# Will this change to a Trainium2 kernel pass its check?

The kernel runs 3 model parts in a row (whispe, codegen350, persimmon) on the 8 cores of one Trainium2 chip. It is written with Tile and Bass and kept as a source tree under src/, which a build step joins into one file. The check builds it, runs it in the instruction-level simulator with the race detector on, and compares the outputs with a reference. The source before the change passes.

## The change

~~~diff
--- a/src/common/attention.py
+++ b/src/common/attention.py
@@ -38,7 +38,7 @@
             for i in range(2):
                 out = rows[:, h, i * PARTS : (i + 1) * PARTS]
                 k.nc.tensor.matmul(out, lhsT=self.nmax[c][:, h, i : i + 1], rhs=k.consts.ident[:], start=True, stop=True)
-        k.nc.vector.tensor_copy(out=self.q[HEAD : HEAD + 1, :, at], in_=rows)
+        k.nc.scalar.copy(out=self.q[HEAD : HEAD + 1, :, at], in_=rows)
     def weights(self, c, h, pair):
         k, nc = self.k, self.k.nc
         ps = k.banks.f32(f"{self.tag}_st", self._next("st"))
--- a/src/schedule.py
+++ b/src/schedule.py
@@ -42,9 +42,9 @@
     for one in (w_qkv.load, w_out.load, w_hand.load, c_norm.load, c_hand.load, p_finish.load):
         one(k, group)
     k.nc.scalar.preload_act_table_set(EXP_SET)
-    k.stream.run(w_plan.LOADS)
+    k.stream.run(w_plan.LOADS[:3])
     k.stream.small(k.nc.sync, group)
-    k.stream.run(c_plan.LOADS)
+    k.stream.run(w_plan.LOADS[3:] + c_plan.LOADS)
     for one in (w_up.load, c_up.load, p_up.load):
         one(k)
     w_attend.prepare(k)
--- a/src/whispe/attend.py
+++ b/src/whispe/attend.py
@@ -17,7 +17,7 @@
     view = side.rearrange("p (s j t) -> p j s t", s=8, t=16)
     j = 2 * c if lead else 0
     return view[:, j : j + 2]
-def send(k, rows, n):
+def send(k, rows):
     src = k["w.mix"][:, 8 * rows.start : 8 * rows.stop]
     k.exchange.scatter(mixed(k, rows.start, rows.stop), src, "R p (S c) -> S p R c")
 def emitter(k, c):
@@ -27,33 +27,28 @@
             out=own, in0=mixed_rows.rearrange(split, s=8, t=16), in1=rec.rearrange(split, s=8, t=16), op=ALU.mult
         )
     return emit
-def scores(a, c):
-    for i in (2 * c, 2 * c + 1):
-        for h in range(2):
-            a.scores(i, h)
-            yield
+ORDER = """
+    s00 s01 v0 s02 v1 s03 v2 s10 m0 f00 s11 f01 v3 s12 f02 v4 s13 f03 v5 f04 f05
+    m1 f10 s20 f11 s21 a0 f12 s22 f13 s23 f14 f15 a1 lead
+    m2 f20 f21 f22 f23 f24 f25 a2 trail
+"""
 def run(k):
     a = k["w.att"]
     k.take("w.mix")
-    ahead = [scores(a, c) for c in range(3)]
-    for n, _ in enumerate(ahead[0]):
-        if n:
-            qkv.values(k, n - 1, 3 + n)
-    fills = [(h, pair) for pair in range(3) for h in range(2)]
-    def some(c, which):
-        for h, pair in fills[which]:
-            a.weights(c, h, pair)
-            if c < 2:
-                next(ahead[c + 1], None)
-    a.max_row(0)
-    some(0, slice(0, 2))
-    for c in range(3):
-        some(c, slice(2, 6))
-        if c < 2:
-            a.max_row(c + 1)
-            some(c + 1, slice(0, 2))
-        a.values(c, emitter(k, c))
-        if c == 1:
-            send(k, LEAD, 64)
-    send(k, TRAIL, 32)
+    for step in ORDER.split():
+        kind, (c, n) = step[0], (int(step[1]), int(step[-1])) if step[1].isdigit() else (0, 0)
+        if step == "lead":
+            send(k, LEAD)
+        elif step == "trail":
+            send(k, TRAIL)
+        elif kind == "s":
+            a.scores(2 * c + n // 2, n % 2)
+        elif kind == "v":
+            qkv.values(k, n, 3 + n % 3)
+        elif kind == "m":
+            a.max_row(c)
+        elif kind == "f":
+            a.weights(c, n % 2, n // 2)
+        else:
+            a.values(c, emitter(k, c))
 
--- a/src/whispe/qkv.py
+++ b/src/whispe/qkv.py
@@ -25,16 +25,14 @@
                 nc.scalar.activation(out=out[:64, h, cols], in_=ps[rows], func=ACT.Identity, bias=b[rows, :])
             else:
                 nc.vector.tensor_scalar(out=out[:64, h, cols], in0=ps[rows], scalar1=b[rows, :], scalar2=None, op0=ALU.add)
-def values(k, third, bank):
+def values(k, i, bank):
     nc, v, h = k.nc, k["w.v"], k["w.h"]
     ps = k.banks.f32("w_v", bank)
-    for n in range(2):
-        i, out = 2 * third + n, ps[:, 0, n * PARTS : (n + 1) * PARTS]
-        add_row(k, out, "w.bv", slice(0, PARTS), start=True, stop=False)
-        for kb in range(8):
-            nc.tensor.matmul(out, lhsT=h[:, kb, i * PARTS : (i + 1) * PARTS], rhs=k["w.wv"][:, kb, :], start=False, stop=kb == 7)
-    got = ps[:, 0, : 2 * PARTS].rearrange("p (i n) -> p i n", i=2)
-    at = slice(2 * third, 2 * third + 2)
-    nc.scalar.copy(out=v[:, 0, at, :64], in_=got[:, :, :64])
-    nc.scalar.copy(out=v[:, 1, at, 64:], in_=got[:, :, 64:])
+    out = ps[:, 0, :PARTS]
+    add_row(k, out, "w.bv", slice(0, PARTS), start=True, stop=False)
+    for kb in range(8):
+        nc.tensor.matmul(out, lhsT=h[:, kb, i * PARTS : (i + 1) * PARTS], rhs=k["w.wv"][:, kb, :], start=False, stop=kb == 7)
+    for head in range(2):
+        at = slice(64 * head, 64 * head + 64)
+        nc.scalar.copy(out=v[:, head, i, at], in_=out[:, at])
 
~~~

## Review

The diff replaces the generator-driven order in run() of src/whispe/attend.py with an ORDER string and drops the parameter n of send. What does the whole file before the change hold: the tiles used, and the order of calls in run()?

~~~text
$ cat -n src/whispe/attend.py | sed -n '1,62p'
1	from src.common.attention import Attention
2	from src.common.landing import mixed
3	from src.common.types import ALU
4	from src.whispe import qkv
5	from src.whispe.config import LEAD, TOKENS, TRAIL
6	BANKS = {"s": (0, 2), "st": (4, 5), "av": 6, "row": 7}
7	def prepare(k):
8	    for x in "qkv":
9	        k.take(f"w.{x}")
10	    k.take("w.p")
11	    k.live["w.att"] = Attention(k, "w", TOKENS, False, BANKS)
12	    k["w.att"].prepare()
13	def owners(k, c):
14	    lead = c < 2
15	    n = 64 if lead else 32
16	    side = k["w.mix"][:, : 8 * 64] if lead else k["w.mix"][:, 8 * 64 :]
17	    view = side.rearrange("p (s j t) -> p j s t", s=8, t=16)
18	    j = 2 * c if lead else 0
19	    return view[:, j : j + 2]
20	def send(k, rows, n):
21	    src = k["w.mix"][:, 8 * rows.start : 8 * rows.stop]
22	    k.exchange.scatter(mixed(k, rows.start, rows.stop), src, "R p (S c) -> S p R c")
23	def emitter(k, c):
24	    def emit(h, mixed_rows, rec):
25	        own, split = owners(k, c)[64 * h : 64 * h + 64], "p (j s t) -> p j s t"
26	        k.nc.vector.tensor_tensor(
27	            out=own, in0=mixed_rows.rearrange(split, s=8, t=16), in1=rec.rearrange(split, s=8, t=16), op=ALU.mult
28	        )
29	    return emit
30	def scores(a, c):
31	    for i in (2 * c, 2 * c + 1):
32	        for h in range(2):
33	            a.scores(i, h)
34	            yield
35	def run(k):
36	    a = k["w.att"]
37	    k.take("w.mix")
38	    ahead = [scores(a, c) for c in range(3)]
39	    for n, _ in enumerate(ahead[0]):
40	        if n:
41	            qkv.values(k, n - 1, 3 + n)
42	    fills = [(h, pair) for pair in range(3) for h in range(2)]
43	    def some(c, which):
44	        for h, pair in fills[which]:
45	            a.weights(c, h, pair)
46	            if c < 2:
47	                next(ahead[c + 1], None)
48	    a.max_row(0)
49	    some(0, slice(0, 2))
50	    for c in range(3):
51	        some(c, slice(2, 6))
52	        if c < 2:
53	            a.max_row(c + 1)
54	            some(c + 1, slice(0, 2))
55	        a.values(c, emitter(k, c))
56	        if c == 1:
57	            send(k, LEAD, 64)
58	    send(k, TRAIL, 32)
~~~

run() before the change calls qkv.values with banks 4, 5 and 6, since n runs 1 to 3 in 3 + n. The new ORDER gives 3 + n % 3, so banks 3, 4 and 5, while line 6 names s (0, 2), st (4, 5), av 6, row 7. Hazards so far: bank 3 shared with a score tile, v4 and v5 interleaved with weights on banks 4 and 5, order of max_row. What do the Attention methods allocate and read?

~~~text
$ cat -n src/common/attention.py | sed -n '1,80p'
1	from src.common.types import ACT, ALU, AXIS, BF16, F32, PARTS
2	HEAD = 64
3	SCALE = 0.125
4	CHUNK = 256
5	class Attention:
6	    def __init__(self, k, tag, tokens, causal, banks):
7	        self.k, self.tag, self.tokens, self.causal, self.banks = k, tag, tokens, causal, dict(banks)
8	        self.q, self.kk, self.v, self.p = (k[f"{tag}.{x}"] for x in "qkvp")
9	        self.wide = 2 if tokens > 512 else 1
10	        self.turns = {"s": 0, "st": 0}
11	        self.nmax = {}
12	    def _next(self, ring):
13	        at = self.turns[ring]
14	        self.turns[ring] += 1
15	        return self.banks[ring][at % len(self.banks[ring])]
16	    def keys(self, c):
17	        return 2 * c + 2 if self.causal else self.tokens // PARTS
18	    def scores(self, i, h):
19	        k, nc = self.k, self.k.nc
20	        c, n = i // 2, self.tokens // self.wide
21	        if c not in self.nmax:
22	            self.nmax[c] = k.small.tile([PARTS, 2, 2], BF16, name=f"{self.tag}_nmax{c}", bufs=1)
23	        ps = k.banks.f32(f"{self.tag}_s", self._next("s"), self.wide)
24	        tile = slice(i * PARTS, (i + 1) * PARTS)
25	        live = min(n, PARTS * (i + 1)) if self.causal else n
26	        for b in range(self.wide):
27	            keys = slice(b * n, b * n + live)
28	            nc.tensor.matmul(ps[:, b, :live], lhsT=self.q[:, h, tile], rhs=self.kk[:, h, keys], start=True, stop=not self.causal)
29	        if self.causal:
30	            nc.tensor.matmul(ps[:, 0, tile], lhsT=k.consts.ident[:], rhs=k["k.mask_q"][:], start=False, stop=True)
31	        out = self.nmax[c][:, h, i % 2 : i % 2 + 1]
32	        nc.vector.tensor_reduce(out=out, in_=ps[:, :, :live], axis=AXIS.XY, op=ALU.max, negate=True)
33	    def max_row(self, c):
34	        k, at = self.k, slice(c * CHUNK, (c + 1) * CHUNK)
35	        ps = k.banks.f32(f"{self.tag}_row", self.banks["row"])
36	        rows = ps[HEAD : HEAD + 1, 0, :].rearrange("p (h n) -> p h n", h=2)
37	        for h in range(2):
38	            for i in range(2):
39	                out = rows[:, h, i * PARTS : (i + 1) * PARTS]
40	                k.nc.tensor.matmul(out, lhsT=self.nmax[c][:, h, i : i + 1], rhs=k.consts.ident[:], start=True, stop=True)
41	        k.nc.vector.tensor_copy(out=self.q[HEAD : HEAD + 1, :, at], in_=rows)
42	    def weights(self, c, h, pair):
43	        k, nc = self.k, self.k.nc
44	        ps = k.banks.f32(f"{self.tag}_st", self._next("st"))
45	        for n in range(2):
46	            i = 2 * pair + n
47	            lo = PARTS if self.causal and i == 2 * c + 1 else 0
48	            masked = self.causal and i >= 2 * c
49	            tile, at = slice(i * PARTS, (i + 1) * PARTS), ps[:, 0, CHUNK * n + lo : CHUNK * (n + 1)]
50	            queries = slice(c * CHUNK + lo, (c + 1) * CHUNK)
51	            nc.tensor.matmul(at, lhsT=self.kk[:, h, tile], rhs=self.q[:, h, queries], start=True, stop=not masked)
52	            if masked:
53	                nc.tensor.matmul(at[:, :PARTS], lhsT=k.consts.ident[:], rhs=k["k.mask_k"][:], start=False, stop=True)
54	        out = self.p[:, c % 2, h, 2 * pair : 2 * pair + 2, :].rearrange("p a n -> p (a n)")
55	        cut = CHUNK + PARTS if self.causal and pair == c else None
56	        if cut:
57	            nc.scalar.activation(out=out[:, :CHUNK], in_=ps[:, 0, :CHUNK], func=ACT.Exp, scale=SCALE)
58	            nc.scalar.activation(out=out[:, cut:], in_=ps[:, 0, cut:], func=ACT.Exp, scale=SCALE)
59	        else:
60	            nc.scalar.activation(out=out, in_=ps[:, 0, :], func=ACT.Exp, scale=SCALE)
61	    def values(self, c, emit):
62	        k, nc, last = self.k, self.k.nc, self.keys(c) - 1
63	        ps = k.banks.f32(f"{self.tag}_av", self.banks["av"])
64	        out = ps[:, 0, :].rearrange("p (h n) -> p h n", h=2)
65	        rec = k.small.tile([PARTS, CHUNK], F32, name=f"{self.tag}_rec")
66	        for h in range(2):
67	            for i in range(last + 1):
68	                lo = PARTS if self.causal and i == last else 0
69	                nc.tensor.matmul(
70	                    out[:, h, lo:], lhsT=self.v[:, h, i, :], rhs=self.p[:, c % 2, h, i, lo:], start=i == 0, stop=i == last
71	                )
72	        for h in range(2):
73	            mine, other = slice(HEAD * h, HEAD * h + HEAD), slice(HEAD - HEAD * h, PARTS - HEAD * h)
74	            nc.scalar.activation(out=rec[mine, :], in_=out[other, h, :], func=ACT.Ln)
75	        nc.scalar.activation(out=rec[:], in_=rec[:], func=ACT.Exp, scale=-1.0)
76	        for h in range(2):
77	            mine = slice(HEAD * h, HEAD * h + HEAD)
78	            emit(h, out[mine, h, :], rec[mine, :])
79	    def prepare(self):
80	        nc = self.k.nc
~~~

Line 23 allocates the score tile through k.banks.f32 with width self.wide, two banks if tokens exceed 512, and lines 41 and 51 tie max_row and weights through row HEAD of q. Which module holds the banks helper, where is it instanced, and who else takes PSUM banks in src/?

~~~text
$ grep -rnE 'banks|BANKS|def f32|space="PSUM"|TOKENS =|LEAD|TRAIL' src
src/main.py:5:from src.common.banks import Banks
src/main.py:25:    with tc.sbuf_pool(name="arena", bufs=1) as sbuf, tc.sbuf_pool(name="small", bufs=2) as small, tc.psum_pool(name="banks", bufs=1) as psum:
src/schedule.py:32:LEAD, TRAIL = range(4), range(4, 6)
src/schedule.py:33:C_LEAD, C_TRAIL = range(2, 4), range(2)
src/schedule.py:75:    w_out.project(k, w.LEAD, 2)
src/schedule.py:77:    w_out.measure(k, w.LEAD)
src/schedule.py:78:    w_out.send(k, w.LEAD, 4, "e.h0", "w.hl0")
src/schedule.py:79:    w_out.keep(k, w.LEAD)
src/schedule.py:80:    w_out.project(k, w.TRAIL, 0)
src/schedule.py:82:    w_out.measure(k, w.TRAIL)
src/schedule.py:83:    w_up.start(k, w.LEAD, "e.h0", 2, 2).run()
src/schedule.py:86:    w_out.send(k, w.TRAIL, 2, "e.h1", "w.hl1")
src/schedule.py:87:    w_out.keep(k, w.TRAIL)
src/schedule.py:89:    w_down.run(k, LEAD, (0, 2, 4, 0), lambda j: behind_tile(k, j))
src/schedule.py:90:    w_up.start(k, w.TRAIL, "e.h1", 2, 4).run()
src/schedule.py:93:    w_hand.total(k, w.LEAD, LEAD, 0)
src/schedule.py:95:    w_down.run(k, TRAIL, (2, 4), lambda j: None)
src/schedule.py:98:    w_hand.store(k, w.LEAD)
src/schedule.py:106:    w_hand.to_rank0(k, w.LEAD)
src/schedule.py:107:    lead, trail = c_up.start(k, c.LEAD, 0), c_up.start(k, c.TRAIL, 2)
src/schedule.py:125:    w_hand.total(k, w.TRAIL, TRAIL, 0)
src/schedule.py:126:    w_hand.store(k, w.TRAIL)
src/schedule.py:128:    w_hand.to_rank0(k, w.TRAIL)
src/schedule.py:129:    c_hand.total(k, c.LEAD, C_LEAD, 0)
src/schedule.py:133:    c_hand.store(k, c.LEAD)
src/schedule.py:134:    c_hand.to_rank0(k, c.LEAD)
src/schedule.py:136:    c_hand.total(k, c.TRAIL, C_TRAIL, 6)
src/schedule.py:137:    c_hand.store(k, c.TRAIL)
src/schedule.py:138:    c_hand.to_rank0(k, c.TRAIL)
src/schedule.py:139:    w_hand.to_output(k, w.LEAD, LEAD, k["p.arrived"])
src/schedule.py:140:    w_hand.to_output(k, w.TRAIL, TRAIL, k["p.arrived"])
src/schedule.py:141:    c_hand.to_output(k, c.LEAD, C_LEAD, k["p.arrived"])
src/schedule.py:142:    c_hand.to_output(k, c.TRAIL, C_TRAIL)
src/common/transpose.py:8:        ps = k.banks.f32(name, bank + half)
src/common/transpose.py:16:    ps = k.banks.f32("warm", bank)
src/common/kit.py:9:    banks: object
src/common/banks.py:7:    def f32(self, name, bank, count=1, parts=PARTS):
src/common/finish.py:1:from src.common.banks import WIDE
src/common/attention.py:6:    def __init__(self, k, tag, tokens, causal, banks):
src/common/attention.py:7:        self.k, self.tag, self.tokens, self.causal, self.banks = k, tag, tokens, causal, dict(banks)
(77 lines in all)
~~~

That output named src/common/banks.py, line 7, as the f32 helper and src/main.py line 25 as the psum pool. The listing stops at 40 of 77 lines, so other holders of banks are not all shown. How does f32 place a tile with count 2 at bank 2?

~~~text
$ cat -n src/common/banks.py | sed -n '1,60p'
1	from src.common.types import BF16, F32, PARTS
2	BANK = 2048
3	WIDE = 512
4	class Banks:
5	    def __init__(self, pool):
6	        self.pool = pool
7	    def f32(self, name, bank, count=1, parts=PARTS):
8	        assert 0 <= bank and bank + count <= 8
9	        return self.pool.tile([parts, count, WIDE], F32, offset=bank * BANK, name=name)
10	    def pair(self, name, bank):
11	        return [self.f32(f"{name}{n}", bank + n) for n in range(2)]
12	    def bf16(self, name, bank, shape):
13	        return self.pool.tile(list(shape), BF16, offset=bank * BANK, name=name)
~~~

The grep also showed src/schedule.py, whose hunk splits w_plan.LOADS at index 3 and puts a stream.small call between the parts. In which order do the loads, small loads and takes run there, and what stands around run() of attend?

~~~text
$ cat -n src/schedule.py | sed -n '24,88p'
24	from src.whispe import norm_in as w_norm
25	from src.whispe import out_proj as w_out
26	from src.whispe import plan as w_plan
27	from src.whispe import qkv as w_qkv
28	STAGES = (
29	    "start", "w.norm", "w.qkv", "w.values", "w.attend", "w.out", "w.up", "w.down", "w.hand", "c.norm", "w.late", "c.qkv", 
30	    "c.attend", "c.up", "c.down", "w.last", "c.hand", "p.norm", "c.late", "p.up", "p.down", "p.finish", "end",
31	)
32	LEAD, TRAIL = range(4), range(4, 6)
33	C_LEAD, C_TRAIL = range(2, 4), range(2)
34	def shards():
35	    return {**w_plan.SHARDS, **c_plan.SHARDS, **p_plan.SHARDS}
36	def buffers(tables):
37	    weights = [*w_plan.WEIGHTS, *c_plan.WEIGHTS, *p_plan.WEIGHTS]
38	    return [*tables, *landing.BUFFERS, *weights, *w_plan.WORK, *c_plan.WORK, *p_plan.WORK]
39	def load(k):
40	    group = []
41	    w_norm.load(k)
42	    for one in (w_qkv.load, w_out.load, w_hand.load, c_norm.load, c_hand.load, p_finish.load):
43	        one(k, group)
44	    k.nc.scalar.preload_act_table_set(EXP_SET)
45	    k.stream.run(w_plan.LOADS)
46	    k.stream.small(k.nc.sync, group)
47	    k.stream.run(c_plan.LOADS)
48	    for one in (w_up.load, c_up.load, p_up.load):
49	        one(k)
50	    w_attend.prepare(k)
51	    k.take_rows("w.xl", w.MINE)
52	    k.consts.late()
53	def fold_weights(k, blocks):
54	    for fb in blocks:
55	        p_fold.weights(k, fb)
56	def behind_tile(k, j):
57	    if j:
58	        w_down.send(k, 0 if j == 1 else j, j + 1)
59	    if j < 3:
60	        p_fold.weights(k, 2 + j)
61	def nothing():
62	    pass
63	def run(k):
64	    w_norm.run(k, w_qkv.Projections(k).step)
65	    k.stream.run(p_plan.UP_LOADS)
66	    k.local_rows(k["w.xl"], k.ins["whispe_x"], w.TILES)
67	    c_rotary.load(k)
68	    p_norm.load(k)
69	    w_attend.run(k)
70	    k.consts.selectors()
71	    c_rotary.tables(k)
72	    w_out.prepare(k)
73	    fold = p_fold.Fold(k, 6)
74	    fold.step(4)
75	    w_out.project(k, w.LEAD, 2)
76	    fold.step(10)
77	    w_out.measure(k, w.LEAD)
78	    w_out.send(k, w.LEAD, 4, "e.h0", "w.hl0")
79	    w_out.keep(k, w.LEAD)
80	    w_out.project(k, w.TRAIL, 0)
81	    fold.step(10)
82	    w_out.measure(k, w.TRAIL)
83	    w_up.start(k, w.LEAD, "e.h0", 2, 2).run()
84	    k.take("p.part2")
85	    fold_weights(k, range(2))
86	    w_out.send(k, w.TRAIL, 2, "e.h1", "w.hl1")
87	    w_out.keep(k, w.TRAIL)
88	    k.stream.run_behind(p_plan.DOWN_LOADS[:2], k["w.arrived0"])
~~~

Banks.f32 places a tile at bank times 2048 in one pool, so a count 2 tile at bank 2 covers bank 3. Each reader of the old tile is issued before the new tile is asked for. schedule.py lines 45 to 47 show stream.run and stream.small in sequence. What are the LOADS in w_plan, and which entries stand from index 3?

~~~text
$ cat -n src/whispe/plan.py | sed -n '1,70p'
1	from src.common.arena import Buffer
2	from src.common.stream import Load, blocked, tall, whole
3	from src.common.types import AXES, BF16
4	SHARDS = {
5	    "whispe_w_q": (None, AXES), "whispe_w_k": (None, AXES), "whispe_w_v": (None, AXES),
6	    "whispe_b_q": (AXES,), "whispe_b_k": (AXES,), "whispe_b_v": (AXES,),
7	    "whispe_w_up": (None, AXES), "whispe_b_up": (AXES,), "whispe_w_down": (AXES, None),
8	}
9	WEIGHTS = [
10	    Buffer("w.wq", (128, 8, 128), BF16, "start", "w.qkv"),
11	    Buffer("w.wk", (128, 8, 128), BF16, "start", "w.qkv"),
12	    Buffer("w.wv", (128, 8, 128), BF16, "start", "w.values"),
13	    Buffer("w.wo", (128, 8, 1024), BF16, "start", "w.out"),
14	    Buffer("w.wup", (128, 8, 512), BF16, "start", "w.late"),
15	    Buffer("w.wdn", (128, 4, 1024), BF16, "start", "w.late"),
16	]
17	WORK = [
18	    Buffer("w.x", (128, 6, 1024), BF16, "start", "w.norm"),
19	    Buffer("w.xl", (128, 1024), BF16, "start", "w.out"),
20	    Buffer("w.junk", (128, 1024), BF16, "start", "w.norm"),
21	    Buffer("w.h", (128, 8, 768), BF16, "w.norm", "w.values"),
22	    Buffer("w.q", (128, 2, 768), BF16, "start", "w.attend"),
23	    Buffer("w.k", (128, 2, 768), BF16, "start", "w.attend"),
24	    Buffer("w.v", (128, 2, 6, 128), BF16, "start", "w.attend"),
25	    Buffer("w.p", (128, 2, 2, 6, 256), BF16, "w.attend", "w.attend"),
26	    Buffer("w.mix", (128, 768), BF16, "w.attend", "w.out"),
27	    Buffer("w.hi", (128, 1024), BF16, "w.out", "w.last"),
28	    Buffer("w.lo", (128, 1024), BF16, "w.out", "w.last"),
29	    Buffer("w.z", (96, 1024), BF16, "w.out", "w.out"),
30	    Buffer("w.hl0", (128, 8, 64), BF16, "w.out", "w.late"),
31	    Buffer("w.hl1", (128, 8, 32), BF16, "w.out", "w.late"),
32	    Buffer("w.hid", (128, 4, 768), BF16, "w.up", "w.late"),
33	    Buffer("w.part", (128, 6, 1024), BF16, "w.down", "w.late"),
34	    Buffer("w.y", (128, 1024), BF16, "w.hand", "c.late"),
35	]
36	LOADS = [
37	    Load("w.wk", whole, blocked("whispe_w_k")),
38	    Load("w.wq", whole, blocked("whispe_w_q")),
39	    Load("w.wv", whole, blocked("whispe_w_v")),
40	    Load("w.wo", whole, tall("whispe_w_o")),
41	    Load("w.wup", whole, blocked("whispe_w_up")),
42	    Load("w.wdn", whole, tall("whispe_w_down")),
43	]
~~~

Index 3 onward is w.wo, w.wup and w.wdn, so the small loads now come before them. More weighty: w.h and w.wv are declared to end at stage w.values, while w.p and w.mix begin at w.attend, and ORDER runs v3, v4 and v5 after f00. prepare() takes w.p in load. How does src/common/arena.py place buffers and take them?

~~~text
$ cat -n src/common/arena.py | sed -n '1,75p'
1	from dataclasses import dataclass
2	from concourse import mybir
3	ALIGN = 64
4	LIMIT = 190 * 1024
5	@dataclass(frozen=True)
6	class Buffer:
7	    name: str
8	    shape: tuple
9	    dtype: object
10	    born: str
11	    dies: str
12	    @property
13	    def size(self):
14	        n = 4 if self.dtype == mybir.dt.float32 else 2
15	        for d in self.shape[1:]:
16	            n *= d
17	        return -(-n // ALIGN) * ALIGN
18	def pack(buffers, stages):
19	    at = {s: i for i, s in enumerate(stages)}
20	    placed, where = [], {}
21	    for b in buffers:
22	        lo, hi = at[b.born], at[b.dies]
23	        assert lo <= hi, f"{b.name} dies before it is born"
24	        busy = sorted((o, o + s) for o, s, l, h in placed if l <= hi and lo <= h)
25	        spot = 0
26	        for start, end in busy:
27	            if start - spot >= b.size:
28	                break
29	            spot = max(spot, end)
30	        assert spot + b.size <= LIMIT, f"{b.name}: no room at {spot} for {b.size} bytes"
31	        assert b.name not in where, f"{b.name} is listed twice"
32	        placed.append((spot, b.size, lo, hi))
33	        where[b.name] = spot
34	    return where
35	class Arena:
36	    def __init__(self, pool, buffers, stages):
37	        self.pool = pool
38	        self.buffers = {b.name: b for b in buffers}
39	        self.where = pack(buffers, stages)
40	    def take(self, name):
41	        b = self.buffers[name]
42	        return self.pool.tile(list(b.shape), b.dtype, offset=self.where[name], name=name.replace(".", "_"))
~~~

arena.py lines 22 to 33 place each buffer first-fit among those whose stages meet, so w.p and w.mix may share bytes with w.h, w.wv or other buffers that end at w.values; take opens a pool tile at that offset. Which buffers stand in the list, with shapes and stages, so that the offsets of w.h, w.wv, w.p and w.mix can be worked out?

~~~text
$ grep -rnE 'Buffer\("(c|p|k|e|r|m|l|g|x|t|i|s)[^"]*".*"(start|w\.norm|w\.qkv|w\.values|w\.attend)", "|BUFFERS =|tables =|buffers\(|f"[a-z.{}]*", \(|Buffer\([^"]' src
src/main.py:14:    Buffer("k.ident", (128, 128), BF16, "start", "end"),
src/main.py:15:    Buffer("k.select", (128, 6, 96), BF16, "start", "end"),
src/main.py:16:    Buffer("k.swap", (128, 128), BF16, "start", "end"),
src/main.py:17:    Buffer("k.mask_q", (128, 128), BF16, "start", "end"),
src/main.py:18:    Buffer("k.mask_k", (128, 128), BF16, "start", "end"),
src/main.py:19:    Buffer("k.ones", (128, 512), BF16, "start", "end"),
src/main.py:20:    Buffer("k.rows", ROWS_SHAPE, BF16, "start", "end"),
src/main.py:26:        k = Kit(tc, tc.nc, ins, outs, Arena(sbuf, schedule.buffers(TABLES), schedule.STAGES), Banks(psum), small)
src/schedule.py:36:def buffers(tables):
src/common/landing.py:3:BUFFERS = [
src/common/landing.py:4:    Buffer("e.mix", (128, 768), BF16, "start", "end"),
src/common/landing.py:5:    Buffer("e.h0", (128, 4096), BF16, "start", "end"),
src/common/landing.py:6:    Buffer("e.h1", (128, 2048), BF16, "start", "end"),
src/common/landing.py:7:    Buffer("e.got", (128, 6144), BF16, "start", "end"),
src/persimmon/plan.py:6:    *(Buffer(f"p.wup{i}", (128, 4, 1024), BF16, "w.qkv", "p.up") for i in range(4)),
src/persimmon/plan.py:7:    *(Buffer(f"p.wdn{i}", (128, 2, 2048), BF16, ("w.up", "c.qkv")[i // 2], "p.down") for i in range(4)),
src/codegen350/plan.py:10:    Buffer("c.wq", (128, 8, 128), BF16, "start", "c.qkv"),
src/codegen350/plan.py:11:    Buffer("c.wk", (128, 8, 128), BF16, "start", "c.qkv"),
src/codegen350/plan.py:12:    Buffer("c.wv", (128, 8, 128), BF16, "start", "c.qkv"),
src/codegen350/plan.py:13:    Buffer("c.wo", (128, 1024), BF16, "start", "c.late"),
src/codegen350/plan.py:14:    Buffer("c.wup", (128, 8, 512), BF16, "start", "c.late"),
src/codegen350/plan.py:15:    Buffer("c.wdn", (128, 4, 1024), BF16, "start", "c.late"),
src/codegen350/plan.py:16:    Buffer("c.cos", (128, 512), BF16, "start", "c.qkv"),
src/codegen350/plan.py:17:    Buffer("c.sin", (128, 512), BF16, "start", "c.qkv"),
src/codegen350/plan.py:20:    Buffer("c.angle", (128, 2, 4, 16), BF16, "start", "w.attend"),
src/codegen350/plan.py:21:    Buffer("c.wide", (128, 2, 4, 128), BF16, "w.attend", "w.attend"),
~~~

With B the end of the start-to-end buffers, wq to sin fill B to B+65536, four p.wup reach B+98304, w.xl ends at B+100352, and w.h lies there to B+112640, where w.q starts. w.p has 12288 bytes, the gap below w.wo only 6144, so w.p lands exactly on w.h; w.mix takes B to B+1536, in w.wq, below w.wv. Where are w.h and w.p taken, and what does take call?

~~~text
$ grep -rnE 'take\(|take_rows|w\.h"|"w\.p"|def take|release|\.live|offset=' src
src/schedule.py:51:    k.take_rows("w.xl", w.MINE)
src/schedule.py:84:    k.take("p.part2")
src/schedule.py:92:    k.take_rows("w.y", w.MINE)
src/schedule.py:100:    k.take_rows("c.y", c.MINE.stop)
src/common/params.py:12:    out = k.live[name] = k.small.tile(shape, dtype, name=name.replace(".", "_"), bufs=1)
src/common/landing.py:16:        k.take(b.name)
src/common/landing.py:18:        k.live[name] = k.nc.dram_tensor(name.replace(".", "_"), list(shape), BF16, addr_space="Shared")
src/common/kit.py:15:    def take(self, name):
src/common/kit.py:16:        self.live[name] = self.arena.take(name)
src/common/kit.py:17:        return self.live[name]
src/common/kit.py:18:    def take_rows(self, name, used):
src/common/kit.py:19:        tile = self.take(name)
src/common/kit.py:23:        return self.live[name]
src/common/arena.py:40:    def take(self, name):
src/common/arena.py:42:        return self.pool.tile(list(b.shape), b.dtype, offset=self.where[name], name=name.replace(".", "_"))
src/common/banks.py:9:        return self.pool.tile([parts, count, WIDE], F32, offset=bank * BANK, name=name)
src/common/banks.py:13:        return self.pool.tile(list(shape), BF16, offset=bank * BANK, name=name)
src/common/stream.py:16:            dma = k.nc.sync.dma_start(out=one.view(k.take(one.buffer)), in_=one.source(k.ins))
src/common/stream.py:21:            tile = k.live.get(one.buffer) or k.take(one.buffer)
src/common/consts.py:8:        self.ident = kit.take("k.ident")
src/common/consts.py:11:        self.ones = kit.take("k.ones")
src/common/consts.py:15:        kit.take("k.rows")
src/common/consts.py:25:            nc.gpsimd.memset(k.take(name)[:], 0.0)
src/common/consts.py:27:        self.swap = k.take("k.swap")
src/common/consts.py:35:        self.select = k.take("k.select")
src/whispe/ffn_down.py:4:    if "w.part" not in k.live:
src/whispe/ffn_down.py:5:        k.take("w.part")
src/whispe/ffn_up.py:9:    if "w.hid" not in k.live:
src/whispe/ffn_up.py:10:        k.take("w.hid")
src/whispe/ffn_up.py:15:        k.live[f"w.arrived{rows.start}"] = scale_block(k, h, kb, k["w.gm"], k["w.bm"])
src/whispe/norm_in.py:9:    x = k.take("w.x")
src/whispe/norm_in.py:27:    x, h, cols = k["w.x"], k["w.h"], slice(half * HALF, (half + 1) * HALF)
src/whispe/norm_in.py:40:    k.take("w.h")
src/whispe/norm_in.py:41:    k.take("w.junk")
src/whispe/hand_over.py:8:    k.live[f"w.total{rows.start}"] = pair = k.banks.pair("w_sum", bank)
src/whispe/plan.py:21:    Buffer("w.h", (128, 8, 768), BF16, "w.norm", "w.values"),
src/whispe/plan.py:25:    Buffer("w.p", (128, 2, 2, 6, 256), BF16, "w.attend", "w.attend"),
src/whispe/out_proj.py:12:    k.take("w.z")
src/whispe/out_proj.py:14:        k.take_rows(name, MINE)
src/whispe/out_proj.py:17:    k.live[f"w.sum{rows.start}"] = pair = k.banks.pair("w_out", bank)
(75 lines in all)
~~~

kit.py lines 15 to 17 show take as arena.take followed by storing the tile; w.h is taken at norm_in.py line 40, and schedule.py takes w.p in prepare in load, before w_norm.run if line 40 lies there. How does a concourse pool treat a tile asked for at an explicit offset over a tile that is still in use: which waits, errors or releases follow?

~~~text
$ grep -rnE '(overlap|releas|stale).*(tile|pool|offset|alloc|slot)|offset: *(int|Opt)|offset=offset' lib/concourse/tile.py
(library or docs, not printed)
~~~

That grep gave one line of tile.py, 2735, which speaks of a Rust file and does not answer for explicit offsets. When two tiles of a pool share bytes at explicit offsets, what orders a later write through one tile against a read through the other?

~~~text
$ grep -rnE 'overlap|explicit offset|offset=' docs
(library or docs, not printed)
~~~

The grep pointed to docs/trainium-docs/programming-models/02-tile.md lines 48 to 65: offset tiles may overlap, and the first write of one waits for the last use of tiles written earlier on its bytes, so write order, not the place of take, seems to count. What does that section say of a read of the older tile after the newer tile was first written, as v3 reads w.h after f00 wrote w.p?

~~~text
$ cat -n docs/trainium-docs/programming-models/02-tile.md | sed -n '46,68p'
(library or docs, not printed)
~~~

The section answers that the first write of an offset tile waits for the last use of tiles written earlier on its bytes; so f00 waits for v5. Remaining question: does the check report a cycle of waits?

## Verdict

1. ORDER moves v3, v4, v5 behind f00; before, the three qkv.values calls ended before max_row(0) and the first weights.
2. plan.py 21 and 25: w.h ends at w.values, w.p is born at w.attend, both 12288 bytes. By arena.py 22-33 w.h lies between w.xl and w.q; w.p fits no lower gap and takes the same bytes (offsets rest on the printed buffer list).
3. Tile page, line 48: the first write of w.p waits for the last use of w.h. That write is the Exp of f00 on scalar (attention.py 60); the last use is the matmul of v5.
4. f00 fills bank 4, f01 bank 5 (lines 15, 44). The matmul of f02 needs bank 4 again, thus the Exp of f00. It stands before v4 and v5 on tensor. v5 also uses bank 5, held by f01 and f03, whose Exps stand behind that of f00. So f00's Exp waits for v5 and v5 waits for f00's Exp: a cycle, the risk that weighs most.
5. Bank 3 under the score tile: banks.py 9 gives offset tiles, each s reduce and each v copy is issued in its own step, before the next tile there is asked for, so the waits are likely acyclic.
6. Scores of each chunk precede its m, and a0 precedes f20, so row 64 and w.p halves are ordered. w.mix lies in w.wq, below w.wv.
7. Open: stream.small before w.wo (stream.py unread) and Copy on scalar; likely harmless.
Result: deadlock.

Forecast: deadlock.

## The check

~~~text
tile_stack_whispe_codegen350_persimmon.py: 42 modules, 1293 lines
E   concourse.bass_interp.DeadlockException: Deadlock detected!
E   Tile w_p_223 (needed by I-561, InstActivation from src/common/attention.py:60) is waiting for a slot of tag 'offset=133760 bytes=12288 bufs=1 align_bytes=32' of pool 'arena' (bufs=1); all of that tag's slots are held by w_h_247.
E   Tile w_st_586 (needed by I-587, InstMatmult from src/common/attention.py:51) is waiting for a slot of tag 'offset=8192 bytes=2048 bufs=1 align_bytes=32' of pool 'banks' (bufs=1); all of that tag's slots are held by w_st_558.
E   If the tiles on a line above must be live at the same time, raise bufs= for their tag or give some of them another tag.
E   If tiles on the same bytes must be live at the same time, give one of them other bytes, for example with offset= or a larger ring window.
Core 0 deadlocked waiting for tile slot w_p_223 (space=SB, bytes=1572864, tag=Some("offset=133760 bytes=12288 bufs=1 align_bytes=32_arena_95")) in I-561
Core 0 deadlocked waiting for tile slot w_st_586 (space=PSUM, bytes=262144, tag=Some("offset=8192 bytes=2048 bufs=1 align_bytes=32_banks_101")) in I-587
(cores stuck: [0]; every core's waits and its program are in check.log)
1 failed
~~~

## Finding the cause

The output answers that there is a cycle at the build: w_p_223 waits for the slot of w_h_247 at offset 133760, and w_st_586 waits for w_st_558 on bank 4. The bytes of w.p must be free while w.h is read. Which buffers does the codegen350 plan list with their shapes and stages, so that a place for w.p below LIMIT 194560 can be worked out?

~~~text
$ grep -rnE 'Buffer\(' src/codegen350/plan.py
10:    Buffer("c.wq", (128, 8, 128), BF16, "start", "c.qkv"),
11:    Buffer("c.wk", (128, 8, 128), BF16, "start", "c.qkv"),
12:    Buffer("c.wv", (128, 8, 128), BF16, "start", "c.qkv"),
13:    Buffer("c.wo", (128, 1024), BF16, "start", "c.late"),
14:    Buffer("c.wup", (128, 8, 512), BF16, "start", "c.late"),
15:    Buffer("c.wdn", (128, 4, 1024), BF16, "start", "c.late"),
16:    Buffer("c.cos", (128, 512), BF16, "start", "c.qkv"),
17:    Buffer("c.sin", (128, 512), BF16, "start", "c.qkv"),
20:    Buffer("c.angle", (128, 2, 4, 16), BF16, "start", "w.attend"),
21:    Buffer("c.wide", (128, 2, 4, 128), BF16, "w.attend", "w.attend"),
22:    Buffer("c.z", (64, 1024), BF16, "c.norm", "c.norm"),
23:    Buffer("c.hl", (128, 8, 64), BF16, "c.norm", "c.attend"),
24:    Buffer("c.raw", (128, 3, 512), BF16, "c.qkv", "c.qkv"),
25:    Buffer("c.turn", (128, 4, 512), BF16, "c.qkv", "c.qkv"),
26:    Buffer("c.q", (128, 2, 512), BF16, "w.late", "c.late"),
27:    Buffer("c.k", (128, 2, 512), BF16, "w.late", "c.late"),
28:    Buffer("c.v", (128, 2, 4, 128), BF16, "w.late", "c.late"),
29:    Buffer("c.p", (128, 2, 2, 4, 256), BF16, "c.attend", "c.late"),
30:    Buffer("c.mix", (128, 512), BF16, "c.attend", "c.late"),
31:    Buffer("c.hid", (128, 4, 512), BF16, "c.up", "c.late"),
32:    Buffer("c.part", (128, 4, 1024), BF16, "c.down", "c.late"),
33:    Buffer("c.y", (128, 1024), BF16, "w.late", "p.finish"),
~~~

The list is that of the codegen350 plan; the persimmon plan is the other half, since buffers() in src/schedule.py joins the WEIGHTS of both before w_plan.WORK and their WORK after it. Which persimmon buffers are live at w.attend or meet the place of w.p?

~~~text
$ grep -rnE 'Buffer\(|ROWS_SHAPE =|WORK|WEIGHTS' src/persimmon/plan.py
5:WEIGHTS = [
6:    *(Buffer(f"p.wup{i}", (128, 4, 1024), BF16, "w.qkv", "p.up") for i in range(4)),
7:    *(Buffer(f"p.wdn{i}", (128, 2, 2048), BF16, ("w.up", "c.qkv")[i // 2], "p.down") for i in range(4)),
9:WORK = [
10:    Buffer("p.z", (64, 1024), BF16, "p.norm", "p.norm"),
11:    Buffer("p.zl", (128, 8, 32), BF16, "p.norm", "p.up"),
12:    Buffer("p.row", (1, 1024), F32, "c.qkv", "c.qkv"),
13:    Buffer("p.part2", (128, 1024), BF16, "w.up", "c.norm"),
14:    Buffer("p.relu", (128, 2, 256), F32, "p.up", "p.up"),
15:    Buffer("p.hid", (128, 8, 256), BF16, "p.up", "p.down"),
16:    Buffer("p.part", (128, 2, 2048), BF16, "p.down", "p.finish"),
17:    Buffer("p.y", (64, 2048), BF16, "p.finish", "p.finish"),
~~~

A point left open in the review is the split of the loads at index 3 in src/schedule.py around stream.small. Does src/common/stream.py keep any count, index or queue state over which splitting LOADS or joining it to c_plan.LOADS would change an order?

~~~text
$ cat -n src/common/stream.py | sed -n '1,50p'
1	from dataclasses import dataclass
2	from src.common.order import behind
3	RING = 12
4	@dataclass(frozen=True)
5	class Load:
6	    buffer: str
7	    view: object
8	    source: object
9	class Stream:
10	    def __init__(self, kit):
11	        self.kit, self.count = kit, 0
12	        self.sems = [kit.tc.alloc_semaphore(f"stream{i}") for i in range(RING)]
13	    def run_behind(self, loads, earlier):
14	        k = self.kit
15	        for one in loads:
16	            dma = k.nc.sync.dma_start(out=one.view(k.take(one.buffer)), in_=one.source(k.ins))
17	            behind(k, dma, earlier, "keeps the queues free for an exchange")
18	    def run(self, loads):
19	        k = self.kit
20	        for one in loads:
21	            tile = k.live.get(one.buffer) or k.take(one.buffer)
22	            sem = self.sems[self.count % RING]
23	            self.count += 1
24	            with k.tc.tile_critical(name=f"load_{one.buffer}", done={(sem, 16): [tile]}):
25	                k.nc.sync.dma_start(out=one.view(tile), in_=one.source(k.ins)).then_inc(sem, 16)
26	    def small(self, queue, group):
27	        k, sem = self.kit, self.kit.tc.alloc_semaphore("small_loads")
28	        tiles = list({id(t): t for t, _, _ in group}.values())
29	        with k.tc.tile_critical(name="small_loads", done={(sem, 16 * len(group)): tiles}):
30	            for _, to, source in group:
31	                queue.dma_start(out=to, in_=source).then_inc(sem, 16)
32	def blocked(name):
33	    return lambda ins: ins[name].rearrange("(p k) n -> p k n", k=8)
34	def tall(name):
35	    return lambda ins: ins[name].rearrange("(m p) n -> p m n", p=128)
36	def whole(t):
37	    return t[:]
~~~

The lists show c.angle, c.wide and the eight buffers from c.wq to c.sin as the codegen350 ones live at w.attend, and four p.wup as the persimmon ones there; stream.py keeps one running count, which the split leaves in the same order. With w.h and w.wv kept through w.attend, w.p goes above w.v. Does the changed kernel then build and pass?

The message names w_p_223 at offset 133760, needed by the Exp at attention.py line 60, waiting for w_h_247. In src/whispe/plan.py line 21 ends w.h at w.values and line 25 starts w.p at w.attend, so pack puts both 12288-byte buffers on the same bytes. The first Exp writes w.p and so waits for the last read of w.h, the matmul of v5. The ORDER string puts f00, f01 and f02 before v5. The matmul of f02 wants bank 4 again (offset 8192), held by w_st_558 until the Exp of f00 has read it, and v5 stands behind it. The ORDER string set this off by moving v3, v4 and v5 into the attention stage without moving the end of w.h.

~~~diff
--- a/src/whispe/plan.py
+++ b/src/whispe/plan.py
@@ -9,7 +9,7 @@
 WEIGHTS = [
     Buffer("w.wq", (128, 8, 128), BF16, "start", "w.qkv"),
     Buffer("w.wk", (128, 8, 128), BF16, "start", "w.qkv"),
-    Buffer("w.wv", (128, 8, 128), BF16, "start", "w.values"),
+    Buffer("w.wv", (128, 8, 128), BF16, "start", "w.attend"),
     Buffer("w.wo", (128, 8, 1024), BF16, "start", "w.out"),
     Buffer("w.wup", (128, 8, 512), BF16, "start", "w.late"),
     Buffer("w.wdn", (128, 4, 1024), BF16, "start", "w.late"),
@@ -18,7 +18,7 @@
     Buffer("w.x", (128, 6, 1024), BF16, "start", "w.norm"),
     Buffer("w.xl", (128, 1024), BF16, "start", "w.out"),
     Buffer("w.junk", (128, 1024), BF16, "start", "w.norm"),
-    Buffer("w.h", (128, 8, 768), BF16, "w.norm", "w.values"),
+    Buffer("w.h", (128, 8, 768), BF16, "w.norm", "w.attend"),
     Buffer("w.q", (128, 2, 768), BF16, "start", "w.attend"),
     Buffer("w.k", (128, 2, 768), BF16, "start", "w.attend"),
     Buffer("w.v", (128, 2, 6, 128), BF16, "start", "w.attend"),
~~~

The kernel likely builds and passes. By the printed list w.p moves from 133760 to 155264 and ends at 167552, c.angle follows it, and both stay below 194560. Buffers born after w.attend keep their places, and w.mix still fits below w.wv.

~~~text
tile_stack_whispe_codegen350_persimmon.py: 42 modules, 1293 lines
Relative error of output 0 in the simulator: 3.464e-03
Relative error of output 1 in the simulator: 4.918e-03
Relative error of output 2 in the simulator: 5.756e-03
1 passed
~~~

The fix was run again with one part left out at a time (lines of the changed kernel):
- src/whispe/plan.py:12: not needed, the check passes without it.
- src/whispe/plan.py:21: needed, the last part left.

What is left of the fix, which passes:

~~~diff
--- a/src/whispe/plan.py
+++ b/src/whispe/plan.py
@@ -18,7 +18,7 @@
     Buffer("w.x", (128, 6, 1024), BF16, "start", "w.norm"),
     Buffer("w.xl", (128, 1024), BF16, "start", "w.out"),
     Buffer("w.junk", (128, 1024), BF16, "start", "w.norm"),
-    Buffer("w.h", (128, 8, 768), BF16, "w.norm", "w.values"),
+    Buffer("w.h", (128, 8, 768), BF16, "w.norm", "w.attend"),
     Buffer("w.q", (128, 2, 768), BF16, "start", "w.attend"),
     Buffer("w.k", (128, 2, 768), BF16, "start", "w.attend"),
     Buffer("w.v", (128, 2, 6, 128), BF16, "start", "w.attend"),
~~~

## Why

In src/whispe/plan.py w.h ended at w.values and w.p began at w.attend, so both got the 12288 bytes at offset 133760. ORDER in src/whispe/attend.py puts f00 and f02 before v5, which reads w.h. At the build, the Exp of f00 (src/common/attention.py line 60) waited for w_h_247, and the matmul of f02 (line 51), ahead of v5, waited for w_st_558 on bank 4, which that Exp reads. Ending w.h at w.attend, with ORDER kept, made the check pass. No run varies single steps of ORDER.

In these runs, w.p on the bytes of w.h held with every qkv.values call before the first weights call and failed with v3 to v5 behind f00, while that later order held with the two on separate bytes.

Read before the verdict: src/whispe/attend.py:1-62, src/common/attention.py:1-80, src/common/banks.py:1-60, src/schedule.py:24-88, src/whispe/plan.py:1-70, src/common/arena.py:1-75, docs/trainium-docs/programming-models/02-tile.md:46-68.
